# Will this change to a Trainium2 kernel pass its check?

The kernel runs 3 model parts in a row (internlm, longf, tinymoe) on the 8 cores of one Trainium2 chip. It is written with Tile and Bass and kept as a source tree under src/, which a build step joins into one file. The check builds it, runs it in the instruction-level simulator with the race detector on, and compares the outputs with a reference. The source before the change passes.

## The change

~~~diff
--- a/src/common/norms.py
+++ b/src/common/norms.py
@@ -34,8 +34,10 @@
     inverse_root(nc, root, var, eps, half)
     nc.vector.tensor_single_scalar(mean, total[:, 0:1], 0.5, ALU.mult)
     spread(nc, wide, z, mean, root, shift)
-    nc.vector.tensor_tensor(wide, wide, gain, ALU.mult)
-    nc.vector.tensor_tensor(out, wide, bias, ALU.add)
+    for h in range(2):
+        rows, columns = slice(64 * h, 64 * h + 64), slice(z.shape[-1] * h, z.shape[-1] * (h + 1))
+        nc.vector.tensor_tensor(wide[rows], wide[rows], gain[rows, columns], ALU.mult)
+        nc.vector.tensor_tensor(out[rows], wide[rows], bias[rows, columns], ALU.add)
 def add_parts(nc, out, parts):
     nc.vector.tensor_tensor(parts[:, 0:4, :], parts[:, 0:4, :], parts[:, 4:8, :], ALU.add)
     nc.vector.tensor_tensor(parts[:, 0:2, :], parts[:, 0:2, :], parts[:, 2:4, :], ALU.add)
--- a/src/longf/config.py
+++ b/src/longf/config.py
@@ -18,5 +18,6 @@
 NEAR = 96
 NEAR_TILES = 3
 NEAR_PARTS = (512, 256)
+NORMS = ("g_a", "b_a", "g_m", "b_m")
 ROW_QKV, ROW_O, ROW_DOWN, ROWS = 0, 1, 2, 3
 
--- a/src/longf/loads.py
+++ b/src/longf/loads.py
@@ -1,7 +1,7 @@
 import concourse.bass as bass
 from src.common.stream import Load
 from src.common.types import P
-from src.longf.config import HALF, HEAD, HEADS, HIDDEN_STEPS, NEAR, OWN, ROW_DOWN, ROW_O, ROW_QKV, STEPS, WIDTH, WORKERS
+from src.longf.config import HALF, HEAD, HEADS, HIDDEN_STEPS, NORMS, OWN, ROW_DOWN, ROW_O, ROW_QKV, STEPS, WIDTH, WORKERS
 HEAD_COLUMNS = HEADS * HEAD
 def by_step(src):
     return src.rearrange("(s p) n -> p s n", p=P)
@@ -26,12 +26,10 @@
 def norm_loads(k, plan):
     for name, columns in (("b_up", slice(0, HIDDEN_STEPS)), ("b_down", slice(HIDDEN_STEPS, None))):
         yield Load(plan.biases, plan.biases[:, columns], k.ins[f"longf_{name}"][:].rearrange("(s p) -> p s", p=P), "gpsimd")
-    for name, tile in plan.near_norm.items():
-        yield Load(tile, tile[:], k.ins[f"longf_{name}"][:].unsqueeze(0).to_broadcast([NEAR, WIDTH]))
-    for name, tile in plan.norm.items():
-        for h in range(2):
-            src = k.ins[f"longf_{name}"][h * HALF : (h + 1) * HALF]
-            yield Load(tile, tile[h * OWN : (h + 1) * OWN, :], src.unsqueeze(0).to_broadcast([OWN, HALF]))
+    for n, name in enumerate(NORMS):
+        yield Load(plan.norms, plan.norms[0:1, n, :], k.ins[f"longf_{name}"][:].unsqueeze(0))
+def spread_norms(k, plan):
+    k.nc.gpsimd.partition_broadcast(plan.norms[:].rearrange("p n c -> p (n c)"), plan.norms[0:1].rearrange("p n c -> p (n c)"), P)
 def own_loads(k, plan, core):
     for h in range(2):
         src = plan.x_rows[bass.ds(core * OWN, OWN), h * HALF : (h + 1) * HALF]
--- a/src/longf/near.py
+++ b/src/longf/near.py
@@ -3,7 +3,7 @@
 from src.common.norms import add_parts, layer_norm
 from src.common.pe import chain, cut, flip
 from src.common.types import ALU, BF16, F32, FN, P
-from src.longf.config import EPS, HIDDEN_STEPS, NEAR, NEAR_PARTS, ROW_DOWN, ROW_O, ROWS, STEPS, WIDTH, WINDOW, WORKERS
+from src.longf.config import EPS, HIDDEN_STEPS, NEAR, NEAR_PARTS, NORMS, ROW_DOWN, ROW_O, ROWS, STEPS, WIDTH, WINDOW, WORKERS
 from src.longf.tokens import rows_of
 COLUMNS = (slice(0, NEAR_PARTS[0]), slice(NEAR_PARTS[0], WIDTH))
 BANKS = [NEAR, 2 * NEAR_PARTS[0]]
@@ -23,8 +23,8 @@
     bias = (k.consts.row(ROW_O, ROWS, NEAR), plan.rows[:])
     wide_chain(k, out, [bias, *((pick[:], rows_of(before, n)) for n, pick in enumerate(plan.picks))], True, False)
 def norm(k, plan, out, z, which):
-    gain, bias = plan.near_norm[f"g_{which}"], plan.near_norm[f"b_{which}"]
-    layer_norm(k.nc, out, z, gain[:], bias[:], EPS, plan.scratch.take(), plan.near_wide[:], k.consts.half[:])
+    gain, bias = (plan.norms[:NEAR, NORMS.index(f"{x}_{which}"), :] for x in "gb")
+    layer_norm(k.nc, out, z, gain, bias, EPS, plan.scratch.take(), plan.near_wide[:], k.consts.half[:])
 def end_projection(k, plan):
     wide_chain(k, plan.near_out, [(plan.near_mix_all[:, r, :], plan.w_o[:, r, :]) for r in range(WORKERS)], False, True)
     norm(k, plan, plan.near_mid[:], plan.near_out[:, 0:WIDTH], "a")
--- a/src/longf/own.py
+++ b/src/longf/own.py
@@ -2,12 +2,12 @@
 from src.common.norms import add_parts, layer_norm_pairs
 from src.common.pe import chain, cut, flip
 from src.common.types import ALU, BF16, CORES, F32, FN, P
-from src.longf.config import EPS, HALF, HIDDEN_STEPS, OWN, ROW_O, ROWS, STEPS, TOKENS, WORKERS
+from src.longf.config import EPS, HALF, HIDDEN_STEPS, NORMS, OWN, ROW_O, ROWS, STEPS, TOKENS, WORKERS
 BLOCKS = HALF // P
 def norm(k, plan, out, sums, residual, which):
     k.nc.vector.tensor_tensor(plan.sum[:], sums, residual[:], ALU.add)
-    gain, bias = plan.norm[f"g_{which}"], plan.norm[f"b_{which}"]
-    layer_norm_pairs(k.nc, out[:], plan.sum[:], gain[:], bias[:], EPS, plan.scratch.take(), plan.wide[:], k.consts.half[:])
+    gain, bias = (plan.norms[:, NORMS.index(f"{x}_{which}"), :] for x in "gb")
+    layer_norm_pairs(k.nc, out[:], plan.sum[:], gain, bias, EPS, plan.scratch.take(), plan.wide[:], k.consts.half[:])
 def project(k, plan):
     out = k.sums.take("out2", [P, HALF], F32)
     pairs = [(k.consts.row(ROW_O, ROWS, OWN), plan.rows[:]), *((plan.mix_all[:, r, :], plan.w_o[:, r, :]) for r in range(WORKERS))]
--- a/src/longf/plan.py
+++ b/src/longf/plan.py
@@ -1,7 +1,7 @@
 from src.common.arena import D, Ring
 from src.common.memory import BIASES, EARLY, GATHERED, LATE, WEIGHTS2, WORK, WORK_END, X_OWN, Y_ALL
 from src.common.types import BF16, CORES, F32, P
-from src.longf.config import HALF, HEADS, HIDDEN_STEPS, NEAR, NEAR_PARTS, NEAR_TILES, OWN, QKV, ROWS, STEPS, TILES, TOKENS, WIDTH
+from src.longf.config import HALF, HEADS, HIDDEN_STEPS, NEAR, NEAR_PARTS, NEAR_TILES, NORMS, OWN, QKV, ROWS, STEPS, TILES, TOKENS, WIDTH
 class Plan:
     def __init__(self, k):
         a = k.arena
@@ -30,9 +30,7 @@
         self.weighted, self.flipped = {}, {}
     def _near(self, k):
         s = k.area(EARLY, LATE)
-        names = ("g_a", "b_a", "g_m", "b_m")
-        self.near_norm = {n: s.take(f"near_{n}", [NEAR, WIDTH], BF16, "proj1-crit2") for n in names}
-        self.norm = {n: s.take(n, [P, HALF], BF16, "proj1-ffn2") for n in names}
+        self.norms = s.take("norms", [P, len(NORMS), WIDTH], BF16, "proj1-ffn2")
         self.x_own = s.take("x2_own", [P, HALF], BF16, "attn2-ffn2")
         self.near_mask = s.take("near_mask", [NEAR, NEAR_TILES * P], BF16, "proj1-crit2")
         self.picks = [s.take("pick", [P, NEAR], BF16, "proj1-crit2") for _ in range(2)]
--- a/src/schedule.py
+++ b/src/schedule.py
@@ -88,7 +88,7 @@
         )
         return {
             "C": lambda: k.consts.late(),
-            "N": lambda: near.constants(k, p),
+            "N": lambda: (near.constants(k, p), loads2.spread_norms(k, p)),
             "X": flip_tokens,
             "P": lambda j: qkv2.project(k, p, j),
             "H": lambda j: qkv2.flip_heads(k, p, j),
--- a/src/score.py
+++ b/src/score.py
@@ -1,8 +1,8 @@
 INTERNLM = """
 R0 F0 G0 R1 I G1 b r E0 J00 J01 F1 J02 J03
-q J10 J11 K0 J12 S0 J13 F2 T0 R2 B E1 Y1
+q J10 J11 K0 J12 S0 J13 F2 T0 R2 B E1
 J20 V0 J21 K1 J22 S1 J23 F3 T1 R3 C N
-J30 V1 J31 K2 J32 S2 J33 F4 T2 R4 Y0
+J30 V1 J31 K2 J32 S2 J33 F4 T2 R4
 J40 V2 J41 K3 J42 S3 J43 O1 T3
 V3 K4 S4 O2 O3 T4 V4
 """
@@ -14,7 +14,7 @@
 w1 t1 v1 X3 P3 H3 w2 w3
 n1 t2 v2 t3 v3 W o0
 n2 n3 n4 n5 o1
-n6 o2 U1 U2 U3 U4 U0 E2
+n6 o2 Y0 Y1 U1 U2 U3 U4 U0 E2
 """
 TINYMOE = """
 m0 m1 L0 m2 A0 L1 D0 A1 E3 Y3 u0 u1 u2 d0 d1 d2 d3 d4 d5 o3 L2 D1 A2 o4 Y2 E4 Y4 D2 L3 A3 L4 D3 A4 D4 Z
~~~

## Review

The diff replaces eight norm tiles by one tile norms, adds a gpsimd partition_broadcast in step N, and moves the score steps Y0 and Y1. Which steps of src/schedule.py do Y, N, R and U stand for?

~~~text
$ cat -n src/schedule.py | sed -n '1,80p'
1	import re
2	from contextlib import ExitStack
3	from src import score
4	from src.common.exchange import exchange
5	from src.common.program import Program
6	from src.internlm import attention as attention1
7	from src.internlm import loads as loads1
8	from src.internlm import output as output1
9	from src.internlm import qkv as qkv1
10	from src.internlm import tokens as tokens1
11	from src.internlm.config import STEPS as STEPS1
12	from src.internlm.config import TILES as TILES1
13	from src.internlm.plan import Plan as Plan1
14	from src.longf import attention as attention2
15	from src.longf import loads as loads2
16	from src.longf import near, own
17	from src.longf import qkv as qkv2
18	from src.longf import tokens as tokens2
19	from src.longf.plan import Plan as Plan2
20	from src.tinymoe import experts as experts3
21	from src.tinymoe import loads as loads3
22	from src.tinymoe import output as output3
23	from src.tinymoe import tokens as tokens3
24	from src.tinymoe.plan import Plan as Plan3
25	QUARTER = STEPS1 // 4
26	class Schedule:
27	    def __init__(self, k):
28	        self.k, self.core, self.pool_core = k, k.nc.sync.partition_id(), k.nc.gpsimd.partition_id()
29	        self.one, self.two, self.three = Plan1(k), Plan2(k), Plan3(k)
30	        self.links = ExitStack()
31	        self.link = None
32	        self.steps = self.internlm() | self.longf() | self.tinymoe()
33	    def connect(self, outs, sends):
34	        self.links.close()
35	        self.link = self.links.enter_context(exchange(self.k.tc, outs, sends))
36	    def play(self, words):
37	        for word in words.split():
38	            name, numbers = re.fullmatch(r"([A-Za-z])(\d*)", word).groups()
39	            self.steps[name](*map(int, numbers))
40	    def begin(self):
41	        self.k.stream.load(loads1.first_loads(self.k, self.one))
42	        self.connect([t[:] for t in self.one.mix_all + self.one.y_all], 2 * TILES1)
43	    def internlm(self):
44	        k, p = self.k, self.one
45	        return {
46	            "I": lambda: k.stream.load(loads1.output_loads(k, p)),
47	            "R": lambda i: tokens1.statistics(k, p, i, self.pool_core),
48	            "F": lambda i: tokens1.flip_tokens(k, p, i),
49	            "G": lambda c: tokens1.fold_gain(k, p, c),
50	            "J": lambda i, q: qkv1.project(k, p, i, range(q * QUARTER, (q + 1) * QUARTER)),
51	            "K": lambda i: qkv1.flip_heads(k, p, i),
52	            "S": lambda i: attention1.weigh(k, p, i),
53	            "T": lambda i: attention1.flip_weights(k, p, i),
54	            "V": lambda i: attention1.mix_values(k, self.link, p, i),
55	            "O": lambda i: output1.project_out(k, self.link, p, i),
56	            "U": lambda i: output1.store_output(k, p, i),
57	        }
58	    def longf(self):
59	        k, p = self.k, self.two
60	        def flip_tokens(j):
61	            tokens2.keep_rows(k, p, self.one, j)
62	            tokens2.flip_tokens(k, p, self.one, j)
63	        def open_links():
64	            arrivals = (p.near_mix_all, *p.near_parts, p.mix_all, p.midT_all, p.parts)
65	            self.connect([t[:] for t in arrivals] + [p.y_rows[:, :]], 7)
66	        group = attention2.near_group()
67	        tile = attention2.tile_group
68	        near_steps = (
69	            lambda: near.begin_projection(k, p, self.one),
70	            lambda: near.end_projection(k, p),
71	            lambda: near.flip_mid(k, p),
72	            lambda: near.lift(k, p),
73	            lambda: near.begin_lower(k, p),
74	            lambda: near.lower(k, self.link, p),
75	            lambda: near.finish(k, p),
76	        )
77	        near_attention = (
78	            lambda: attention2.weigh(k, p, group),
79	            lambda: attention2.flip_weights(k, p, group),
80	            lambda: (attention2.mix_values(k, p, group, p.near_mix[:]), attention2.gather_near(self.link, p)),
~~~

O and U belong to internlm; Y and the play order were not in these lines. What does the rest of src/schedule.py give for Y, E, N and the run order?

~~~text
$ cat -n src/schedule.py | sed -n '81,160p'
81	        )
82	        own_steps = (
83	            lambda: attention2.scatter_own(self.link, p),
84	            lambda: own.project(k, p),
85	            lambda: own.gather_mid(k, self.link, p),
86	            lambda: own.scatter_parts(self.link, p),
87	            lambda: (own.finish(k, self.link, p), own.store_output(k, p)),
88	        )
89	        return {
90	            "C": lambda: k.consts.late(),
91	            "N": lambda: near.constants(k, p),
92	            "X": flip_tokens,
93	            "P": lambda j: qkv2.project(k, p, j),
94	            "H": lambda j: qkv2.flip_heads(k, p, j),
95	            "Q": open_links,
96	            "q": lambda: k.stream.load(loads2.head_loads(k, p, self.pool_core)),
97	            "b": lambda: k.stream.load(loads2.bias_loads(k, p, self.core)),
98	            "r": lambda: k.stream.load(loads2.row_loads(k, p)),
99	            "B": lambda: k.stream.load(loads2.norm_loads(k, p)),
100	            "W": lambda: self.k.stream.load(loads2.own_loads(k, p, self.core)),
101	            "w": lambda j: attention2.weigh(k, p, tile(j)),
102	            "t": lambda j: attention2.flip_weights(k, p, tile(j)),
103	            "v": lambda j: attention2.mix_values(k, p, tile(j), p.mix[:, j * 128 : (j + 1) * 128]),
104	            "a": lambda n: near_attention[n](),
105	            "n": lambda n: near_steps[n](),
106	            "o": lambda n: own_steps[n](),
107	            "u": lambda f: own.lift(k, p, f),
108	            "d": lambda s: own.lower(k, p, s),
109	        }
110	    def tinymoe(self):
111	        k, p = self.k, self.three
112	        rows = self.two.near_y[:]
113	        sums, hidden = {}, {}
114	        def lift(x):
115	            sums[x] = experts3.lift(k, p, x)
116	        def gate(x):
117	            hidden[x] = experts3.gate(k, p, x, sums[x])
118	        def lower(x):
119	            if x == 0:
120	                self.sums = experts3.output_banks(k)
121	            experts3.lower(k, p, x, hidden[x], self.sums)
122	        def last():
123	            output3.partial(k, p, self.sums, rows)
124	            self.connect([p.parts[:], p.y_all[:]], 2)
125	            output3.reduce(k, self.link, p)
126	        token_steps = (
127	            lambda: tokens3.flip_tokens(k, p, rows),
128	            lambda: tokens3.scales(k, p, rows),
129	            lambda: tokens3.factors(k, p),
130	        )
131	        return {
132	            "M": lambda: self.k.stream.load(loads3.small_loads(k, p)),
133	            "E": lambda x: self.k.stream.load(loads3.lift_loads(k, p, x)),
134	            "Y": lambda x: self.k.stream.load(loads3.lower_loads(k, p, x)),
135	            "m": lambda n: token_steps[n](),
136	            "L": lift,
137	            "A": gate,
138	            "D": lower,
139	            "Z": last,
140	        }
141	def run(tc, ins, outs, stack):
142	    with tc.manual_schedule():
143	        s = Schedule(Program(tc, ins, outs, stack))
144	        s.begin()
145	        for words in (score.INTERNLM, score.CROSSING, score.LONGF, score.TINYMOE):
146	            s.play(words)
147	        s.links.close()
~~~

Y and E are streamed loads of tinymoe expert weights, B streams norm_loads, and N follows C in the score, before J30; Y1 and Y0 move behind o2. On which queues do stream loads run?

~~~text
$ cat -n src/common/stream.py | sed -n '1,80p'
1	from dataclasses import dataclass
2	from itertools import cycle, groupby
3	from typing import Any
4	@dataclass(frozen=True)
5	class Load:
6	    tile: Any
7	    out: Any
8	    src: Any
9	    queue: str = "sync"
10	class Stream:
11	    def __init__(self, tc, ring=24, soft=8):
12	        self.tc, self.nc, self.count = tc, tc.nc, 0
13	        self.hard = cycle([tc.alloc_semaphore(f"stream_{n}") for n in range(ring)])
14	        self.soft = cycle([tc.alloc_semaphore(f"soft_{n}") for n in range(soft)])
15	    def load(self, loads):
16	        for _, group in groupby(loads, key=lambda load: id(load.tile)):
17	            group = [(next(self.soft if load.queue == "gpsimd" else self.hard), load) for load in group]
18	            self.count += 1
19	            with self.tc.tile_critical(name=f"load_{self.count}", done={(sem, 16): [load.tile] for sem, load in group}):
20	                for sem, load in group:
21	                    getattr(self.nc, load.queue).dma_start(out=load.out, in_=load.src).then_inc(sem, 16)
~~~

What do the tile allocators in src/common/arena.py do with the life strings such as proj1-ffn2, and what do they refuse?

~~~text
$ cat -n src/common/arena.py | sed -n '1,80p'
1	from math import prod
2	from src.common.types import BYTES
3	SLOT = 36_864
4	A, B, C, D = (n * SLOT for n in range(4))
5	SMALL = 4 * SLOT
6	END = 212_800
7	BANK = 2048
8	PHASES = ("load", "attn1", "proj1", "attn2", "crit2", "ffn2", "moe", "moe2", "out")
9	def size_of(shape, dtype):
10	    return -(-prod(shape[1:]) * BYTES[dtype] // 32) * 32
11	class Arena:
12	    def __init__(self, tc, stack):
13	        self.pool = stack.enter_context(tc.sbuf_pool(name="arena", bufs=1))
14	        self.banks = stack.enter_context(tc.psum_pool(name="banks", bufs=1))
15	        self.spots = []
16	        self.count = 0
17	    def fresh(self, name):
18	        self.count += 1
19	        return f"{name}_{self.count}"
20	    def claim(self, name, at, size, life):
21	        first, last = (PHASES.index(x) for x in (life.split("-") * 2)[:2])
22	        assert at % 32 == 0 and at + size <= END, (name, at, size)
23	        for other, lo, hi, since, until in self.spots:
24	            clash = at < hi and lo < at + size and first <= until and since <= last
25	            assert not clash, f"{name} and {other} share bytes"
26	        self.spots.append((name, at, at + size, first, last))
27	    def put(self, name, shape, dtype, at):
28	        label = self.fresh(name)
29	        return self.pool.tile(list(shape), dtype, name=label, tag=label, offset=at)
30	    def sbuf(self, name, shape, dtype, at, life):
31	        self.claim(name, at, size_of(shape, dtype), life)
32	        return self.put(name, shape, dtype, at)
33	    def psum(self, name, shape, dtype, bank):
34	        assert bank + -(-prod(shape[1:]) * BYTES[dtype] // BANK) <= 8, name
35	        label = self.fresh(name)
36	        return self.banks.tile(list(shape), dtype, name=label, tag=label, offset=bank * BANK)
37	class Area:
38	    def __init__(self, arena, start, end):
39	        self.arena, self.at, self.end = arena, start, end
40	    def _room(self, name, shape, dtype, count=1):
41	        at = self.at
42	        self.at += size_of(shape, dtype) * count
43	        assert self.at <= self.end, f"{name} ends at {self.at}, past {self.end}"
44	        return at
45	    def take(self, name, shape, dtype, life):
46	        return self.arena.sbuf(name, shape, dtype, self._room(name, shape, dtype), life)
47	    def ring(self, name, shape, dtype, count, life):
48	        return Ring(self.arena, name, shape, dtype, self._room(name, shape, dtype, count), count, life)
49	class Banks:
50	    def __init__(self, arena, banks, width=1):
51	        self.arena, self.places, self.turn = arena, banks[::width], 0
52	    def take(self, name, shape, dtype):
53	        bank = self.places[self.turn % len(self.places)]
54	        self.turn += 1
55	        return self.arena.psum(name, shape, dtype, bank)
56	class Ring:
57	    def __init__(self, arena, name, shape, dtype, at, count, life):
58	        self.arena, self.name, self.shape, self.dtype, self.at, self.count, self.turn = arena, name, list(shape), dtype, at, count, 0
59	        self.size = size_of(shape, dtype)
60	        arena.claim(name, at, self.size * count, life)
61	    def take(self):
62	        at = self.at + self.size * (self.turn % self.count)
63	        self.turn += 1
64	        return self.arena.put(self.name, self.shape, self.dtype, at)
~~~

Which byte offsets do EARLY, LATE, BIASES and the weight areas have in src/common/memory.py?

~~~text
$ cat -n src/common/memory.py | sed -n '1,80p'
1	from src.common.arena import C, D, END
2	from src.common.program import CONSTANTS_END
3	WEIGHTS2 = CONSTANTS_END
4	X_OWN = WEIGHTS2 + 23_040
5	Y_ALL = X_OWN + 2560
6	BIASES = Y_ALL + 5 * 4096
7	WORK = BIASES + 1792
8	WORK_END = END
9	EARLY = C
10	LATE = C + 12_288
11	GATHERED = D + 8192
~~~

Which tiles does src/longf/plan.py place in the area from EARLY to LATE, in which order and with which sizes and lives?

~~~text
$ cat -n src/longf/plan.py | sed -n '1,75p'
1	from src.common.arena import D, Ring
2	from src.common.memory import BIASES, EARLY, GATHERED, LATE, WEIGHTS2, WORK, WORK_END, X_OWN, Y_ALL
3	from src.common.types import BF16, CORES, F32, P
4	from src.longf.config import HALF, HEADS, HIDDEN_STEPS, NEAR, NEAR_PARTS, NEAR_TILES, OWN, QKV, ROWS, STEPS, TILES, TOKENS, WIDTH
5	class Plan:
6	    def __init__(self, k):
7	        a = k.arena
8	        s = k.area(WEIGHTS2, X_OWN)
9	        self.w_qkv = s.take("w2_qkv", [P, STEPS, QKV], BF16, "load-attn2")
10	        self.w_o = s.take("w2_o", [P, STEPS, WIDTH], BF16, "load-ffn2")
11	        self.w_up = s.take("w2_up", [P, STEPS, HIDDEN_STEPS * P], BF16, "load-ffn2")
12	        self.w_down = s.take("w2_down", [P, HIDDEN_STEPS, WIDTH], BF16, "load-ffn2")
13	        s = k.area(BIASES, WORK)
14	        self.rows = s.take("rows", [ROWS, WIDTH], BF16, "load-ffn2")
15	        self.b_up = s.take("b_up", [HIDDEN_STEPS, P], BF16, "load-ffn2")
16	        self._attention(k)
17	        self._near(k)
18	        self._own(k)
19	    def _attention(self, k):
20	        s = k.area(WORK, WORK_END)
21	        self.xT = s.ring("x2T", [P, STEPS, P], BF16, 2, "attn2")
22	        self.qkv = s.take("qkv2", [P, TILES, QKV], BF16, "attn2-crit2")
23	        self.qkT = s.take("qk2T", [P, 2, TOKENS], BF16, "attn2-crit2")
24	        self.small = s.ring("small2", [P, 4, HEADS], F32, 4, "attn2-crit2")
25	        self.mix = s.take("mix2", [P, TOKENS], BF16, "attn2-ffn2")
26	        self.near_mix = s.take("near_mix", [P, NEAR], BF16, "attn2-crit2")
27	        self.near_mix_all = s.take("near_mix_all", [P, CORES, NEAR], BF16, "attn2-crit2")
28	        self.mix_all = s.take("mix2_all", [P, CORES, OWN], BF16, "attn2-ffn2")
29	        self.near_hidden = s.take("near_hidden", [P, HIDDEN_STEPS, NEAR], BF16, "crit2")
30	        self.weighted, self.flipped = {}, {}
31	    def _near(self, k):
32	        s = k.area(EARLY, LATE)
33	        names = ("g_a", "b_a", "g_m", "b_m")
34	        self.near_norm = {n: s.take(f"near_{n}", [NEAR, WIDTH], BF16, "proj1-crit2") for n in names}
35	        self.norm = {n: s.take(n, [P, HALF], BF16, "proj1-ffn2") for n in names}
36	        self.x_own = s.take("x2_own", [P, HALF], BF16, "attn2-ffn2")
37	        self.near_mask = s.take("near_mask", [NEAR, NEAR_TILES * P], BF16, "proj1-crit2")
38	        self.picks = [s.take("pick", [P, NEAR], BF16, "proj1-crit2") for _ in range(2)]
39	        self.biases = s.take("biases", [P, HIDDEN_STEPS + STEPS], BF16, "proj1-ffn2")
40	        self.eighth = s.take("b_down_eighth", [P, STEPS], F32, "proj1-ffn2")
41	        s = k.area(LATE, LATE + 24_576)
42	        self.weights = s.ring("weights2", [P, 3, P], BF16, 4, "attn2-crit2")
43	        self.weightsT = s.ring("weights2T", [P, 3, P], BF16, 4, "attn2-crit2")
44	        self.near_wide = s.take("near_wide", [NEAR, WIDTH], BF16, "crit2")
45	        self.near_mid = s.take("near_mid", [NEAR, WIDTH], BF16, "crit2")
46	        self.near_midT = s.take("near_midT", [P, STEPS, NEAR], BF16, "crit2")
47	        self.near_part = [s.take("near_part", [NEAR, width], BF16, "crit2") for width in NEAR_PARTS]
48	        self.near_sum = s.take("near_sum", [NEAR, WIDTH], F32, "crit2")
49	        s = k.area(Y_ALL, Y_ALL + 4096)
50	        self.near_y = s.take("near_y", [NEAR, WIDTH], BF16, "crit2-out")
51	        self.scratch = s.ring("scratch2", [P, 24], F32, 2, "crit2-ffn2")
52	        s = k.area(GATHERED, GATHERED + 12_288)
53	        self.near_parts = [s.take("near_parts", [NEAR, CORES, width], BF16, "attn2-crit2") for width in NEAR_PARTS]
54	    def _own(self, k):
55	        s = k.area(Y_ALL + 12_288, BIASES)
56	        self.part = s.take("part2", [P, CORES, STEPS, OWN], BF16, "ffn2")
57	        self.mid = s.take("mid2", [P, HALF], BF16, "ffn2")
58	        self.midT = s.take("mid2T", [P, STEPS, OWN], BF16, "ffn2")
59	        s = k.area(D + 1536, GATHERED)
60	        self.hidden = s.take("hidden2", [P, HIDDEN_STEPS, TOKENS], BF16, "ffn2")
61	        self.wide = s.take("wide2", [P, HALF], BF16, "ffn2")
62	        self.y = s.take("y2", [P, HALF], BF16, "ffn2")
63	        s = k.area(X_OWN, Y_ALL)
64	        self.sum = s.take("sum2", [P, HALF], F32, "ffn2")
65	        self.total = s.take("total2", [P, STEPS, OWN], BF16, "ffn2")
66	        s = k.area(GATHERED + 12_288, GATHERED + 28_672)
67	        self.midT_all = s.take("mid2T_all", [P, CORES, STEPS, OWN], BF16, "attn2-ffn2")
68	        s = k.area(D + 28_672, D + 36_864)
69	        self.parts = s.take("parts2", [P, CORES, STEPS * OWN], BF16, "attn2-ffn2")
70	        self.x_rows = k.nc.dram_tensor("x2_rows", [TOKENS, WIDTH], BF16)
71	        self.y_rows = k.nc.dram_tensor("y2_rows", [TOKENS, WIDTH], BF16)
~~~

Which values do HALF, OWN, WIDTH, NEAR and TILES have in src/longf/config.py?

~~~text
$ cat -n src/longf/config.py | sed -n '1,25p'
1	TOKENS = 512
2	WIDTH = 768
3	TILES = TOKENS // 128
4	HEAD = 64
5	HEADS = 2
6	WORKERS = 6
7	STEPS = WIDTH // 128
8	QKV = 3 * HEADS * HEAD
9	HIDDEN = 3072
10	HIDDEN_STEPS = HIDDEN // 8 // 128
11	OWN = TOKENS // 8
12	HALF = WIDTH // 2
13	SCALE = 0.125
14	EPS = 1e-5
15	WINDOW = 128
16	FIRST_TILE = 1
17	SOURCE_CORES = 3
18	NEAR = 96
19	NEAR_TILES = 3
20	NEAR_PARTS = (512, 256)
21	ROW_QKV, ROW_O, ROW_DOWN, ROWS = 0, 1, 2, 3
~~~

norms takes 4 x 1536 = 6144 bytes from EARLY and lives to ffn2, where near_norm ended at crit2; later tiles shift down 3072 bytes. Hazards to settle: shared bytes, the in-place broadcast, the load waits, and delayed Y0 and Y1. Where do the library stubs define partition_broadcast?

~~~text
$ grep -rnE 'partition_broadcast|load_library' lib/concourse
(library or docs, not printed)
~~~

The library grep pointed to bass_core_rust.pyi lines 190 and 269. What does the stub demand of partition_broadcast, overlap included?

~~~text
$ cat -n lib/concourse/bass_core_rust.pyi | sed -n '180,259p'
(library or docs, not printed)
~~~

No lib line shown covers an in-place broadcast. Where does src/tinymoe/plan.py put gate, up and down of each expert, and with which lives, set against norms at C?

~~~text
$ cat -n src/tinymoe/plan.py | sed -n '1,50p'
1	from src.common.arena import A, B, C, D
2	from src.common.memory import WORK, WORK_END, Y_ALL
3	from src.common.types import BF16, CORES, F32, P
4	from src.tinymoe.config import COLUMNS, EXPERTS, HIDDEN, HIDDEN_STEPS, STEPS, TOKENS, WIDTH
5	MATRIX = 12_288
6	PLACES = (
7	    (A, "attn1-moe", A + 2 * MATRIX, "attn1-moe"),
8	    (B, "load-moe", B + 2 * MATRIX, "load-moe"),
9	    (C + MATRIX, "moe-moe2", C, "moe-moe2"),
10	    (A, "moe2", A + 2 * MATRIX, "moe2"),
11	    (D, "moe-moe2", D + 2 * MATRIX, "moe-moe2"),
12	)
13	class Plan:
14	    def __init__(self, k):
15	        a = k.arena
16	        self.gate, self.up, self.down = [], [], []
17	        for lift, lift_life, lower, lower_life in PLACES:
18	            self.gate.append(a.sbuf("gate", [P, STEPS, HIDDEN], BF16, lift, lift_life))
19	            self.up.append(a.sbuf("up", [P, STEPS, HIDDEN], BF16, lift + MATRIX, lift_life))
20	            self.down.append(a.sbuf("down", [P, HIDDEN_STEPS, WIDTH], BF16, lower, lower_life))
21	        s = k.area(WORK, WORK_END)
22	        self.hT = s.take("hT", [P, STEPS, TOKENS], BF16, "moe-moe2")
23	        self.mean_square = s.take("mean_square3", [TOKENS, 1], F32, "moe-moe2")
24	        self.scale = s.take("scale3", [TOKENS, 1], F32, "moe-moe2")
25	        self.high = s.take("high", [TOKENS, 1], BF16, "moe-moe2")
26	        self.low = s.take("low", [TOKENS, 1], F32, "moe-moe2")
27	        self.scales = s.take("scales", [TOKENS, 2, TOKENS], BF16, "moe-moe2")
28	        self.root = s.take("root3", [P, TOKENS], F32, "moe-moe2")
29	        self.factor = s.take("factor", [P, EXPERTS, TOKENS], F32, "moe-moe2")
30	        self.gated = s.ring("gated", [P, HIDDEN_STEPS, TOKENS], F32, 2, "moe-moe2")
31	        self.lifted = s.ring("lifted", [P, HIDDEN_STEPS, TOKENS], F32, 2, "moe-moe2")
32	        self.hidden = s.ring("hidden3", [P, HIDDEN_STEPS, TOKENS], BF16, 2, "moe-moe2")
33	        self.junk = s.take("junk3", [TOKENS, WIDTH // 2], BF16, "moe-moe2")
34	        s = k.area(Y_ALL - 256, Y_ALL)
35	        self.gain = s.take("gain3", [P, STEPS // 2, 2], BF16, "attn2-moe2")
36	        self.gates = s.take("gates", [TOKENS, EXPERTS], BF16, "attn2-moe2")
37	        s = k.area(B, B + 18_432)
38	        self.part = s.take("part3", [TOKENS, WIDTH], F32, "out")
39	        self.parts = s.take("parts3", [TOKENS, CORES, COLUMNS], F32, "out")
40	        self.total = s.take("total3", [TOKENS, COLUMNS], BF16, "out")
41	        self.y_all = s.take("y3_all", [TOKENS, CORES, COLUMNS], BF16, "out")
~~~

Expert 2 puts down at C from moe on, after norms ends at ffn2, so the claim does not clash there. Which tiles of internlm lie at A and B, and what else lies where norms, Y0 and Y1 go?

~~~text
$ cat -n src/internlm/plan.py | sed -n '1,40p'
1	from src.common.arena import A, C, D, Ring
2	from src.common.memory import BIASES, GATHERED, WORK, WORK_END, X_OWN, Y_ALL
3	from src.common.types import BF16, CORES, F32, P
4	from src.internlm.config import CHUNKS, COLUMNS, HEAD, QUERIES, STEPS, TILES, TURNED, WEIGHTS, WIDTH
5	ORDER = (1, 2, 3, 4, 0)
6	class Plan:
7	    def __init__(self, k):
8	        a = k.arena
9	        tiles = range(TILES)
10	        self.x = [a.sbuf("x", [P, WIDTH], BF16, C + 4096 * i, "load-attn1") for i in tiles]
11	        size, at, self.w = STEPS // CHUNKS, C + 20_480, []
12	        for c in range(CHUNKS):
13	            self.w.append([])
14	            for name, width in WEIGHTS:
15	                self.w[c].append(a.sbuf(name, [P, size, width], BF16, at, "load-attn1"))
16	                at += size * width * 2
17	        self.xT = Ring(a, "xT", [P, STEPS, P], BF16, D, 2, "attn1")
18	        self.mix_all = [a.sbuf("mix_all", [P, CORES, QUERIES, P], BF16, GATHERED + 4096 * i, "load-proj1") for i in tiles]
19	        self.w_o = a.sbuf("w_o", [P, CORES, QUERIES, COLUMNS], BF16, D + 28_672, "load-proj1")
20	        self.y = Ring(a, "y", [P, COLUMNS], BF16, D, 3, "proj1-attn2")
21	        self.x_own = a.sbuf("x_own", [P, TILES, COLUMNS], BF16, X_OWN, "load-proj1")
22	        self.y_all = [a.sbuf("y_all", [P, CORES, COLUMNS], BF16, Y_ALL + 4096 * ORDER.index(i), "load-attn2") for i in tiles]
23	        self.junk = Ring(a, "junk", [P, WIDTH], BF16, A + 24_576, 1, "load")
24	        s = k.area(WORK, WORK_END)
25	        self.gain = s.take("gain", [P, STEPS], BF16, "load-attn1")
26	        self.cos = s.take("cos", [P, TILES, HEAD // 2], BF16, "load-attn1")
27	        self.sin = s.take("sin", [P, TILES, HEAD // 2], BF16, "load-attn1")
28	        self.root = s.take("root", [P, TILES], F32, "load-attn1")
29	        self.mean_square = s.take("mean_square", [P, TILES], F32, "load-attn1")
30	        self.raw = s.ring("raw", [P, TURNED, HEAD], BF16, 1, "attn1")
31	        self.qk = s.ring("qk", [P, TURNED, HEAD], BF16, 1, "attn1")
32	        self.part = s.ring("part", [P, 2, TURNED, HEAD], BF16, 1, "attn1")
33	        self.qkT = s.take("qkT", [P, TILES, TURNED, P], BF16, "attn1")
34	        self.v = s.take("v", [P, TILES, HEAD], BF16, "attn1")
35	        self.weights = s.ring("weights", [P, TILES, P], BF16, 2, "attn1")
36	        self.weightsT = s.ring("weightsT", [P, TILES, QUERIES, P], BF16, 1, "attn1")
37	        self.small = s.ring("small", [P, 4, QUERIES], F32, 4, "attn1")
38	        self.mix = s.ring("mix", [P, QUERIES, P], BF16, 3, "attn1")
39	        self.flipped, self.projected, self.heads, self.weighted = {}, {}, {}, {}
~~~

x at C to C+8192 lay there until attn1. Which lines of src/internlm read plan.x, so that the last reader of x_0 and x_1 can be set against step B?

~~~text
$ grep -rnE 'plan\.x\b|\.x\[|plan\.junk' src
src/tinymoe/tokens.py:13:    mean_square(nc, plan.mean_square[:], rows, SOURCE_WIDTH, plan.junk[:])
src/internlm/tokens.py:16:    mean_square(k.nc, plan.mean_square[:, one], plan.x[i][:], WIDTH, plan.junk.take()[:])
src/internlm/tokens.py:18:    k.nc.gpsimd.tensor_copy(plan.x_own[:, i, :], plan.x[i][:, bass.ds(core * COLUMNS, COLUMNS)])
src/internlm/tokens.py:21:    blocks = plan.x[i][:].rearrange("t (p s) -> t s p", s=STEPS)
src/internlm/loads.py:11:    x = [Load(plan.x[i], plan.x[i][:], k.ins["internlm_x"][i * P : (i + 1) * P, :], queues[i]) for i in range(TILES)]
~~~

The last result put the readers of x in tokens.py lines 16, 18 and 21, so R and F are the readers; R0, R1, F0 and F1 stand ahead of B. The in-place broadcast stays open: does the check accept it?

## Verdict

1. The change merges eight norm tiles into norms, fills partition 0 by four loads, broadcasts in step N, slices layer_norm_pairs by halves and moves Y0 and Y1 behind o2.
2. Bytes: norms covers C to C+6144 (4 x 1536) until ffn2. Its neighbours there are x_0 and x_1 until attn1 and down of expert 2 from moe, so the claim in arena.py lines 21 to 26 holds. Later tiles move down by 3072 bytes inside EARLY to LATE.
3. Reuse: R0, F0, R1 and F1 stand before B, and Y2 after o4.
4. Loads: the four DMAs have different semaphores in done; the broadcast and Vector readers wait for the tile.
5. Y0 takes the junk bytes at A+24576, last used by R4, and Y1 lies in B. Both still precede D0 and D1. The loads stand behind earlier work, so no cycle was found.
6. Values: partitions 64 to 127 take columns 384 to 767, matching the old halves; both inputs start in one quadrant.
7. The heaviest risk is the broadcast whose output includes its input row. Row 0 is likely rewritten with equal values; no line that was read decides whether the check accepts this, so it stays open. The outcome is likely a pass.

Forecast: passes.

## The check

~~~text
tile_stack_internlm_longf_tinymoe.py: 35 modules, 1110 lines
Relative error of output 0 in the simulator: 3.731e-03
Relative error of output 1 in the simulator: 7.224e-03
Relative error of output 2 in the simulator: 8.281e-03
1 passed
~~~

## What the pass rests on

The changed kernel passed, with relative errors 3.731e-03, 7.224e-03 and 8.281e-03, so the check accepted the in-place broadcast, though the pass does not show why. With norms listed as finished under only the first of its four load semaphores, does the race detector object at the broadcast?

Stream.load lists a tile in done under the semaphore of each of its loads, so the Pool broadcast of step N waits for all four rows of norms. The patch keeps the loads, semaphores and increments, but lists norms under the semaphore of its first load (g_a) alone. Nothing should then order the DMA writes of b_a, g_m and b_m before the broadcast that reads and rewrites their bytes. The run should end with a data race between such a load and partition_broadcast, even if the bytes arrive in time.

~~~diff
--- a/src/common/stream.py
+++ b/src/common/stream.py
@@ -7,6 +7,7 @@
     out: Any
     src: Any
     queue: str = "sync"
+    counted: bool = True
 class Stream:
     def __init__(self, tc, ring=24, soft=8):
         self.tc, self.nc, self.count = tc, tc.nc, 0
@@ -16,7 +17,7 @@
         for _, group in groupby(loads, key=lambda load: id(load.tile)):
             group = [(next(self.soft if load.queue == "gpsimd" else self.hard), load) for load in group]
             self.count += 1
-            with self.tc.tile_critical(name=f"load_{self.count}", done={(sem, 16): [load.tile] for sem, load in group}):
+            with self.tc.tile_critical(name=f"load_{self.count}", done={(sem, 16): [load.tile] if load.counted else [] for sem, load in group}):
                 for sem, load in group:
                     getattr(self.nc, load.queue).dma_start(out=load.out, in_=load.src).then_inc(sem, 16)
 
--- a/src/longf/loads.py
+++ b/src/longf/loads.py
@@ -27,7 +27,7 @@
     for name, columns in (("b_up", slice(0, HIDDEN_STEPS)), ("b_down", slice(HIDDEN_STEPS, None))):
         yield Load(plan.biases, plan.biases[:, columns], k.ins[f"longf_{name}"][:].rearrange("(s p) -> p s", p=P), "gpsimd")
     for n, name in enumerate(NORMS):
-        yield Load(plan.norms, plan.norms[0:1, n, :], k.ins[f"longf_{name}"][:].unsqueeze(0))
+        yield Load(plan.norms, plan.norms[0:1, n, :], k.ins[f"longf_{name}"][:].unsqueeze(0), counted=n == 0)
 def spread_norms(k, plan):
     k.nc.gpsimd.partition_broadcast(plan.norms[:].rearrange("p n c -> p (n c)"), plan.norms[0:1].rearrange("p n c -> p (n c)"), P)
 def own_loads(k, plan, core):
~~~

Data race: the race detector should stop the run with a RaceCondition on the norms tile, between a DMA load of b_a, g_m or b_m on sync and the partition_broadcast on Pool.

~~~text
tile_stack_internlm_longf_tinymoe.py: 35 modules, 1111 lines
E   concourse.bass_interp.WorkerRaceCondition: Worker process crashed during simulation: 5 (exit code 1), 8 (exit code 1)
E   Worker 5 raised bass_rust.RaceCondition: Single-core race (core 4)
E   READ(norms_50_164) without proper synchronization with prior op WRITE(norms_50_164) that updates stream_2 to 32, but this READ only waited on stream_2 >= 16. The prior op is SDMA packets on HWDGE queue of SP (qSPDynamicHW) engines 0 (#23 on engine 0).
E   Prior Instruction I-614 :  SP DMACopy wait:S[stream_2]>=16 out=[dt.bfloat16@norms_50_164_set+768:[[3072, 1], [1, 768]]] in=[dt.bfloat16@longf_b_a_set:[[768, 1], [1, 768]]] queue=qSPDynamicHW mode=Copy oob_is_err=True cce_op=AluOpType.bypass single_packet=False ant_dge_precooked=True  update:S[stream_2]+=16 layer=timed_kernel
E   Current Instruction I-771 :  PL PartitionBroadcast wait:S[stream_1]>=32 out=[dt.uint32@norms_50_164_set:[[1536, 128], [1, 1536]]] in=[dt.uint32@norms_50_164_set:[[1536, 1], [1, 1536]]] isa_opcode=240 verify=True op_name=PartitionBroadcast _channels=128  update:S[Pool_88]++1 layer=timed_kernel
E   Prior WRITE AP: PhysicalAccessPattern(ap=[[3072, 1], [1, 768]], offset=768, dtype=dt.bfloat16, dynamic_ap_info=None, memref='norms_50_164', memsetref='norms_50_164_set', shape_register=None, bass_ap=None)
E   Current READ AP: PhysicalAccessPattern(ap=[[1536, 1], [1, 1536]], offset=0, dtype=dt.uint32, dynamic_ap_info=None, memref='norms_50_164', memsetref='norms_50_164_set', shape_register=None, bass_ap=None)
E   Shadow view of prior WRITE:335
E   Shadow view of current READ:410
E   Prior Instruction Traceback:
E     File "test_sim_stack_internlm_longf_tinymoe.py", line 1161, in test_tile_stack_internlm_longf_tinymoe
E       _rtest()
E     File "test_sim_stack_internlm_longf_tinymoe.py", line 867, in test_tile_stack_internlm_longf_tinymoe
E       _ret = tile_stack_internlm_longf_tinymoe_kernel(tc, ins, outs)
E     File "src/main.py:11, in tile_stack_internlm_longf_tinymoe_kernel
E       schedule__run(tc, ins, outs, stack)
E     File "src/schedule.py:146, in schedule__run
E       s.play(words)
E     File "src/schedule.py:39, in play
E       self.steps[name](*map(int, numbers))
E     File "src/schedule.py:99, in <lambda>
E       "B": lambda: k.stream.load(longf_loads__norm_loads(k, p)),
E     File "src/common/stream.py:22, in load
E       getattr(self.nc, load.queue).dma_start(out=load.out, in_=load.src).then_inc(sem, 16)
E   Current Instruction Traceback:
E     File "test_sim_stack_internlm_longf_tinymoe.py", line 1161, in test_tile_stack_internlm_longf_tinymoe
E       _rtest()
E     File "test_sim_stack_internlm_longf_tinymoe.py", line 867, in test_tile_stack_internlm_longf_tinymoe
E       _ret = tile_stack_internlm_longf_tinymoe_kernel(tc, ins, outs)
E     File "src/main.py:11, in tile_stack_internlm_longf_tinymoe_kernel
E       schedule__run(tc, ins, outs, stack)
E     File "src/schedule.py:146, in schedule__run
E       s.play(words)
E     File "src/schedule.py:39, in play
E       self.steps[name](*map(int, numbers))
E     File "src/schedule.py:91, in <lambda>
E       "N": lambda: (longf_near__constants(k, p), longf_loads__spread_norms(k, p)),
E     File "src/longf/loads.py:32, in longf_loads__spread_norms
E       k.nc.gpsimd.partition_broadcast(plan.norms[:].rearrange("p n c -> p (n c)"), plan.norms[0:1].rearrange("p n c -> p (n c)"), common_types__P)
E   caused by RuntimeError: in instruction I-771: OpDebugInfo(OpDebugInfoData { op_name: None, tensorizer_id: None, filename: Some("tile_stack_internlm_longf_tinymoe.py"), lineno: Some(717), bass_funcname: Some("longf_loads__spread_norms"), kernel_name: Some("test_tile_stack_internlm_longf_tinymoe:timed_kernel"), 
E   (The other workers' errors are in this exception's `raised`, and on stderr.)
1 failed
~~~

## Why

The change passes with the four row loads of norms ordered before the broadcast of step N: Stream.load in src/common/stream.py lists the tile in done under the semaphore of every load. The try kept loads and increments but listed norms under its first semaphore alone. It ended in a RaceCondition on core 4: PartitionBroadcast on Pool waited for stream_1 >= 32, while the load of longf_b_a updates stream_2 to 32 and the read was covered only to stream_2 >= 16. The runs do not isolate the new placement, the later Y0 and Y1, the halves in layer_norm_pairs or the broadcast onto its own input row. In these runs, tiles filled by several loads held with each load's semaphore listed for them, and norms failed when listed under the first alone.

Read before the verdict: src/schedule.py:1-80, src/schedule.py:81-160, src/common/stream.py:1-80, src/common/arena.py:1-80, src/common/memory.py:1-80, src/longf/plan.py:1-75, src/longf/config.py:1-25, lib/concourse/bass_core_rust.pyi:180-259, src/tinymoe/plan.py:1-50, src/internlm/plan.py:1-40.
